# Will this change to a Trainium2 kernel pass its check?

The kernel runs 3 model parts in a row (unet, rnnt, qwen05) on the 8 cores of one Trainium2 chip. It is written with Tile and Bass and kept as a source tree under src/, which a build step joins into one file. The check builds it, runs it in the instruction-level simulator with the race detector on, and compares the outputs with a reference. The source before the change passes.

## The change

~~~diff
--- a/src/common/exchange.py
+++ b/src/common/exchange.py
@@ -8,5 +8,10 @@
     with k.tc.collective(replica_groups=ALL, shared_outs=[dst], sems=1, stream=stream) as cc:
         (recv,) = cc.sems
         inc = cc.remote_dma_broadcast_einops(dst, src, remote_sem=recv, sizes=sizes or None, **word)
-        cc.wait_inc(recv, inc, acquire=[dst])
+        if stream in ("main", "kv0", "keys0"):
+            for n in range(7):
+                cc.wait_inc(recv, inc // 8, block_collective=True)
+            cc.wait_inc(recv, inc // 8, acquire=[dst], block_collective=True)
+        else:
+            cc.wait_inc(recv, inc, acquire=[dst])
 
~~~

## Review

The diff splits one receive wait in src/common/exchange.py into eight waits of inc // 8 with block_collective=True for the streams main, kv0 and keys0. What does the whole helper look like around the hunk, and what are its arguments?

~~~text
$ cat -n src/common/exchange.py | sed -n '1,40p'
1	from src.common.shapes import CORES
2	ALL = [list(range(CORES))]
3	def gather(k, dst, src, pattern, stream="main", **sizes):
4	    _send(k, dst, src, stream, sizes, repeat=pattern)
5	def scatter(k, dst, src, pattern, stream="main", **sizes):
6	    _send(k, dst, src, stream, sizes, rearrange=pattern)
7	def _send(k, dst, src, stream, sizes, **word):
8	    with k.tc.collective(replica_groups=ALL, shared_outs=[dst], sems=1, stream=stream) as cc:
9	        (recv,) = cc.sems
10	        inc = cc.remote_dma_broadcast_einops(dst, src, remote_sem=recv, sizes=sizes or None, **word)
11	        cc.wait_inc(recv, inc, acquire=[dst])
~~~

The printed helper shows _send at lines 7-11 of src/common/exchange.py, reached from gather and scatter, with one semaphore per collective block. Which callers in src/ pass which stream?

~~~text
$ grep -rnE 'gather\(|scatter\(|collective|stream|wait_inc|exchange' src
src/qwen/layer.py:20:        k.stream.window(f"keys{l}{h}", first)
src/qwen/layer.py:27:        self.k.stream.window(f"units{l}{h}", first)
src/qwen/layer.py:29:        self.k.stream.window(f"down{l}{h}", first)
src/qwen/feed.py:1:from src.common.exchange import gather, scatter
src/qwen/feed.py:12:    gather(k, every[:], out[:].rearrange("p t n -> p (t n)"), "R p f -> S p R f", stream=f"rows_of_{h}")
src/qwen/feed.py:20:            w = k.stream[f"qwen_{name}{l}"]
src/qwen/feed.py:31:    nc, w = k.nc, k.stream[f"qwen_down{l}"]
src/qwen/feed.py:42:    scatter(k, parts[:], part[:], "R p S f -> S p R f", stream=f"parts{h}")
src/qwen/project.py:1:from src.common.exchange import gather
src/qwen/project.py:25:        project(nc, ps[:, n, :], k.stream[f"qwen_{name}{l}"], 0, xg)
src/qwen/project.py:33:    gather(k, every[:], send[:].rearrange("p n t -> p (n t)"), "R p f -> S p R f", stream=f"kv{h}")
src/qwen/project.py:44:        project(nc, ps[:, m, :], k.stream[f"qwen_q{l}"], m, xg)
src/qwen/attention.py:39:        project(nc, ps[:, m, :], k.stream[f"qwen_o{l}"], m, mix)
src/qwen/load.py:5:from src.common.stream import Load, matrix
src/schedule.py:2:from src.common.stream import Stream
src/schedule.py:13:    k.stream = Stream(k, unet_loads(k.ins) + rnnt_loads(k.ins) + qwen_loads(k.ins), WINDOWS)
src/common/output.py:1:from src.common.exchange import gather
src/common/output.py:16:        gather(self.k, self.every[:, :, :, :], self.rows[:], "R (i s) c -> S i R s c", stream="rows", s=RUN)
src/common/stream.py:29:        self.sems = [k.tc.alloc_semaphore(f"stream_{n}") for n in range(SEMS)]
src/common/exchange.py:3:def gather(k, dst, src, pattern, stream="main", **sizes):
src/common/exchange.py:4:    _send(k, dst, src, stream, sizes, repeat=pattern)
src/common/exchange.py:5:def scatter(k, dst, src, pattern, stream="main", **sizes):
src/common/exchange.py:6:    _send(k, dst, src, stream, sizes, rearrange=pattern)
src/common/exchange.py:7:def _send(k, dst, src, stream, sizes, **word):
src/common/exchange.py:8:    with k.tc.collective(replica_groups=ALL, shared_outs=[dst], sems=1, stream=stream) as cc:
src/common/exchange.py:11:        cc.wait_inc(recv, inc, acquire=[dst])
src/common/groupnorm.py:1:from src.common.exchange import gather
src/common/groupnorm.py:25:    gather(k, every[:], own[:].rearrange("p h s t -> p (h s t)"), "R p f -> S p R f")
src/common/kernel.py:4:        self.consts = self.stream = None
src/rnnt/mlp.py:10:        project(nc, ps[:, m, :], k.stream["rnnt_o"], m, trail[:, :, rows])
src/rnnt/mlp.py:36:            project(nc, ps[:, m, :], k.stream["rnnt_mup"], a * half + m, h)
src/rnnt/mlp.py:43:        project(nc, ps[:, m, :], k.stream["rnnt_mdown"], m, hid)
src/rnnt/steps.py:17:    nc, w, batches = k.nc, k.stream["rnnt_in"], []
src/rnnt/steps.py:36:                k.nc.tensor.matmul(ps[:, j, at : at + RUN], lhsT=block(k.stream["rnnt_back"], t, slot, u), rhs=state[:, t, :], start=False,
src/rnnt/load.py:4:from src.common.stream import matrix
src/unet/output.py:9:        project(nc, ps[:], k.stream["unet_o"], m, mix)
src/unet/layer.py:15:        k.stream.window("start")
src/unet/attention.py:22:            k.stream.window("values", first)
src/unet/load.py:5:from src.common.stream import matrix
src/unet/qkv.py:1:from src.common.exchange import gather
(49 lines in all)
~~~

Callers shown are feed.py:12 and :42, project.py:33, output.py:16 and groupnorm.py:25, which passes no stream and so uses main; src/unet/qkv.py imports gather, but no call in it is among the lines printed. From the call wait_inc in the diff: where do the libraries define it, block_collective and the broadcast?

~~~text
$ grep -rnE 'block_collective|def wait_inc|def remote_dma_broadcast_einops|def collective\b' lib/concourse
(library or docs, not printed)
~~~

The grep pointed to lib/concourse/tile.py line 727 for wait_inc. What does wait_inc do with the increment, with acquire and with block_collective=True, and does a sequence of partial waits accumulate?

~~~text
$ cat -n lib/concourse/tile.py | sed -n '727,806p'
(library or docs, not printed)
~~~

wait_inc declares that the semaphore will gain inc. For a block's own semaphore, block_collective=True makes it a wait that Pool executes: later sends, signals and waits of this collective stay behind it on the Pool queue until the count is reached. Collectives of another stream or of other replica groups are not kept behind it, save where they take the same semaphore. The earlier grep printed a gather without stream at src/common/groupnorm.py:25, hence main. What tiles does that gather send and receive, and which accesses follow?

~~~text
$ cat -n src/common/groupnorm.py | sed -n '1,60p'
1	from src.common.exchange import gather
2	from src.common.norm import rsqrt
3	from src.common.shapes import ALU, AX, BF16, CORES, F32, P
4	def group_matrix(k, tiles, groups, size):
5	    nc, width = k.nc, tiles * P
6	    member = k.sb("member", [groups, width], BF16)
7	    nc.gpsimd.memset(member[:], 1.0)
8	    for sign, base in ((1, 0), (-1, size - 1)):
9	        nc.gpsimd.affine_select(out=member[:], in_=member[:], pattern=[[sign, width]], compare_op=ALU.is_ge, fill=0.0,
10	                                base=base, channel_multiplier=-sign * size)
11	    out = k.sb("groups", [P, tiles, 3, P], BF16)
12	    for j in range(tiles):
13	        lo, hi = max(j - 1, 0), min(j + 2, tiles)
14	        ps = k.ps("groups_ps", [P, 3, P], bank=j % 4)
15	        part = ps[:, lo - j + 1 : hi - j + 1, :]
16	        nc.tensor.matmul(part, lhsT=member[:, j * P : (j + 1) * P], rhs=member[:, lo * P : hi * P], start=True, stop=True)
17	        nc.vector.tensor_copy(out[:, j, lo - j + 1 : hi - j + 1, :], part)
18	    return out
19	def share_sums(k, sums):
20	    nc, tiles = k.nc, sums.shape[2]
21	    own = k.sb("gn_own", [P, 2, 2, tiles], BF16)
22	    nc.vector.tensor_copy(own[:, 0], sums[:])
23	    last = nc.vector.tensor_tensor(out=own[:, 1], in0=sums[:], in1=own[:, 0], op=ALU.subtract)
24	    every = k.sb("gn_all", [P, CORES, 4 * tiles], BF16)
25	    gather(k, every[:], own[:].rearrange("p h s t -> p (h s t)"), "R p f -> S p R f")
26	    return every[:].rearrange("p r (h s t) -> p r h s t", h=2, s=2), last
27	def group_scale(k, every, groups, gain, bias, count, eps, bank):
28	    nc, tiles = k.nc, every.shape[4]
29	    ps = k.ps("gn_ps", [P, tiles, CORES, 2, 2], bank=bank)
30	    first = None
31	    for j in range(tiles):
32	        near = [i for i in (j - 1, j, j + 1) if 0 <= i < tiles]
33	        for i in near:
34	            mm = nc.tensor.matmul(ps[:, j], lhsT=groups[:, i, j - i + 1, :], rhs=every[:, :, :, :, i], start=i == near[0], stop=i == near[-1])
35	            first = first or mm
36	    tot = k.sb("gn_tot", [P, 2, tiles], F32)
37	    nc.vector.tensor_reduce(out=tot[:].rearrange("p s t -> p t s"), in_=ps[:].rearrange("p t r h s -> p t s (r h)"), axis=AX.X, op=ALU.add)
38	    s1, s2 = tot[:, 0], tot[:, 1]
39	    a, b, t = (k.sb(n, [P, tiles], F32) for n in ("gn_a", "gn_b", "gn_t"))
40	    nc.vector.scalar_tensor_tensor(out=b[:], in0=s1, scalar=-1.0 / count**2, in1=s1, op0=ALU.mult, op1=ALU.mult)
41	    nc.vector.scalar_tensor_tensor(out=b[:], in0=s2, scalar=1.0 / count, in1=b[:], op0=ALU.mult, op1=ALU.add)
42	    nc.vector.tensor_scalar(out=b[:], in0=b[:], scalar1=0.0, scalar2=eps, op0=ALU.max, op1=ALU.add)
43	    rsqrt(nc, a[:], b[:], t[:])
44	    nc.vector.tensor_tensor(out=a[:], in0=a[:], in1=gain, op=ALU.mult)
45	    nc.vector.scalar_tensor_tensor(out=b[:], in0=s1, scalar=-1.0 / count, in1=a[:], op0=ALU.mult, op1=ALU.mult)
46	    nc.vector.tensor_tensor(out=b[:], in0=b[:], in1=bias, op=ALU.add)
47	    return a, b, first, mm
~~~

Lines 19-26 of src/common/groupnorm.py show gn_own written by vector and gathered on main into gn_all, a view of which is returned; the matmuls at line 34 read the argument every of group_scale. The diff divides inc, so its size matters: where do the libraries define remote_wait_inc, the return value of the broadcast, and its lowering?

~~~text
$ grep -rnE 'remote_wait_inc|remote_sem_inc|inc_per|total_inc|data_deps_only|return inc' lib/concourse/bass.py
(library or docs, not printed)
~~~

The first grep of lib/concourse pointed to lib/concourse/tile.py line 952 for remote_dma_broadcast_einops, whose return the helper divides by 8. How much does one broadcast add to the receive semaphore, and is that a multiple of 8?

~~~text
$ cat -n lib/concourse/tile.py | sed -n '952,1031p'
(library or docs, not printed)
~~~

In lib/concourse/bass.py only lines 848-853 mention remote_wait_inc, and they delegate to super; lib/concourse/tile.py:1009 returns remote_sem_inc() of the trigger, so its size is still unknown. Where do the stubs describe these two?

~~~text
$ grep -rnE 'def remote_wait_inc|def remote_sem_inc|data_deps_only|remote_wait_inc.*(total|cumul|sum)|max.*remote_wait|remote_sem_inc' lib/concourse
(library or docs, not printed)
~~~

The grep pointed to lib/concourse/bass_core_rust.pyi line 350 for remote_wait_inc and to lib/concourse/mybir.pyi lines 1175 and 1192, which give no body for remote_sem_inc. Does the stub say whether successive increments accumulate and what the broadcast adds per peer?

~~~text
$ cat -n lib/concourse/bass_core_rust.pyi | sed -n '284,363p'
(library or docs, not printed)
~~~

The stub lines 284-363 give signatures and settle neither running totals nor increment size. The seven partial waits sit at counts below the full inc, which increments of different peers may reach in any order. What do the docs say of the race detector on partial counts, and of increments per broadcast?

~~~text
$ grep -rnE '[Ss]emaphore race|partial (count|wait)|remote_sem_inc|wait_inc|different increments|any order|ambiguous|race detector' docs
(library or docs, not printed)
~~~

The docs grep showed docs/trainium-docs/programming-models/02-tile.md lines 328-329 on where a wait_inc is traced, and nothing on partial counts. The verdict turns on how the detector treats a wait that increments of several peers can meet: what do the libraries state about that?

~~~text
$ grep -rnE '[Ss]emaphore ?[Rr]ace|SemRace|ambiguous (wait|sem|inc)|which increments?|other increments|could (also )?(be )?(satisf|met|meet)|different (sets|increments)|any (subset|of the increments)|partial (count|wait|arrival)' lib/concourse
(library or docs, not printed)
~~~

The grep pointed to lib/concourse/race_detector.pyi line 42 for the class SemaphoreRace and to a comment on mixed increments at ring_allgather_16_cores.py:720. Does the detector's stub state when a wait met by several possible sets of increments is an error?

~~~text
$ cat -n lib/concourse/race_detector.pyi | sed -n '1,80p'
(library or docs, not printed)
~~~

The stub lists SemaphoreRace as a RaceCondition at lib/concourse/race_detector.pyi:42 but those lines do not state its rule. Lowering and the size of inc also stay unread. The weighing rests on the partial counts. Does the check report the waits at these counts as a semaphore race?

## Verdict

1. The change: for main, kv0 and keys0, one wait_inc for inc becomes eight of inc // 8, each with block_collective=True. groupnorm.py:25 passes no stream, so main; project.py:33 passes kv{h}.
2. Before: exchange.py:11 declared inc once, with acquire=[dst]. By tile.py:739-746 the marker itself executed nothing; accesses of dst that the core made afterwards, among others, waited for the announced arrivals.
3. Now: by tile.py:746-749 each wait executes on Pool. Seven have no acquire; the eighth names dst. If the increments add up, it waits for 8 * (inc // 8), equal to inc only when inc divides by 8. The value of inc was not read, so a short last wait, and with it a data race on gn_all (read by the matmuls at groupnorm.py:34), stays open.
4. Deadlock: tile.py:771-773 warns of a deadlock of the group where a send of the same collective held behind the executed wait belongs to the counted set, or where a peer needs that send before it can send what is counted. In _send the broadcast at line 10 precedes the waits. The order in which this kernel's streams come on the Pool queue was not read, so this stays open, likely harmless.
5. Heaviest risk: the recv count is raised by several senders, likely in no fixed order. The old wait was for the full count. The first seven counts lie below it, so arrivals of different peers can meet them. race_detector.pyi:42 names SemaphoreRace without its rule; the detector likely reports such an executed wait.
6. Outcome: semaphore race, likely at the first partial wait on main.

Forecast: semaphore race.

## The check

~~~text
tile_stack_unet_rnnt_qwen05.py: 40 modules, 1062 lines
E   concourse.bass_interp.WorkerRaceCondition: Worker process crashed during simulation: 1 (exit code 1), 2 (exit code 1), 3 (exit code 1), 4 (exit code 1), 5 (exit code 1), 6 (exit code 1), 7 (exit code 1), 8 (exit code 1)
E   Worker 1 raised bass_rust.SemaphoreRace: Pool (I-248) waits for semaphore $122 collective_0_88 >= 2, which can be met by core 3 (I-243) (incremented it to 2) and also by core 0 (I-243) (incremented it to 4): on hardware the wait may pass after either.
E   (The other workers' errors are in this exception's `raised`, and on stderr.)
1 failed
~~~

## Finding the cause

The result answers yes: on worker 1 the race detector reports Pool (I-248) waiting for collective_0_88 >= 2, which core 3's or core 0's increment can meet. Does check.log name other waits, other semaphores or the source line of I-248?

~~~text
$ grep -rnE 'SemaphoreRace|collective_0_|I-248|I-243|exchange.py|can be met' check.log
29:bass_rust.SemaphoreRace: Pool (I-248) waits for semaphore $122 collective_0_88 >= 2, which can be met by core 3 (I-243) (incremented it to 2) and also by core 1 (I-243) (incremented it to 4): on hardware the wait may pass after either.
43:bass_rust.SemaphoreRace: Pool (I-248) waits for semaphore $122 collective_0_88 >= 2, which can be met by core 3 (I-243) (incremented it to 2) and also by core 0 (I-243) (incremented it to 4): on hardware the wait may pass after either.
57:bass_rust.SemaphoreRace: Pool (I-248) waits for semaphore $122 collective_0_88 >= 2, which can be met by core 3 (I-243) (incremented it to 2) and also by core 4 (I-243) (incremented it to 4): on hardware the wait may pass after either.
71:bass_rust.SemaphoreRace: Pool (I-248) waits for semaphore $122 collective_0_88 >= 2, which can be met by core 3 (I-243) (incremented it to 2) and also by core 7 (I-243) (incremented it to 4): on hardware the wait may pass after either.
87:bass_rust.SemaphoreRace: core 1 (I-243) increments semaphore 122:collective_0_88 from 2 to 4 and is ordered neither after Pool (I-248)'s wait for it >= 2 nor after core 3 (I-243) (incremented it to 2), which that wait counted: on hardware it may land first and be what that wait saw instead.
101:bass_rust.SemaphoreRace: Pool (I-248) waits for semaphore $122 collective_0_88 >= 2, which can be met by core 3 (I-243) (incremented it to 2) and also by core 2 (I-243) (incremented it to 12): on hardware the wait may pass after either.
115:bass_rust.SemaphoreRace: Pool (I-248) waits for semaphore $122 collective_0_88 >= 2, which can be met by core 3 (I-243) (incremented it to 2) and also by core 5 (I-243) (incremented it to 14): on hardware the wait may pass after either.
131:bass_rust.SemaphoreRace: core 3 (I-243) increments semaphore 122:collective_0_88 from 2 to 4 and is ordered neither after Pool (I-248)'s wait for it >= 2 nor after core 6 (I-243) (incremented it to 2), which that wait counted: on hardware it may land first and be what that wait saw instead.
146:E   Worker 1 raised bass_rust.SemaphoreRace: Pool (I-248) waits for semaphore $122 collective_0_88 >= 2, which can be met by core 3 (I-243) (incremented it to 2) and also by core 0 (I-243) (incremented it to 4): on hardware the wait may pass after either.
~~~

The nine matching lines of check.log (29 to 146) name one semaphore, collective_0_88, one wait, Pool (I-248) for >= 2, and the incrementing I-243 of several cores; they show no source line for I-248. Can one executed wait for the full inc keep the Pool wait and remove the partial counts?

The log names Pool (I-248) waiting for collective_0_88 >= 2, while I-243 of several cores increments that semaphore: core 3 to 2, core 0 or core 1 to 4 (check.log:43 and :29). By these messages the wait for 2 may pass after either of the two increments named; check.log:87 (core 1 against core 3) and :131 (core 3 against core 6) report the same wait from the side of the increment. src/common/exchange.py:10 is the broadcast that every core runs, and the loop of seven added by the change waits for inc // 8 with block_collective=True, which by lib/concourse/tile.py:746 executes on Pool. The first turn of that loop likely is I-248. The old line announced the whole inc, at which no sender remains outstanding, and executed nothing itself.

~~~diff
--- a/src/common/exchange.py
+++ b/src/common/exchange.py
@@ -9,9 +9,7 @@
         (recv,) = cc.sems
         inc = cc.remote_dma_broadcast_einops(dst, src, remote_sem=recv, sizes=sizes or None, **word)
         if stream in ("main", "kv0", "keys0"):
-            for n in range(7):
-                cc.wait_inc(recv, inc // 8, block_collective=True)
-            cc.wait_inc(recv, inc // 8, acquire=[dst], block_collective=True)
+            cc.wait_inc(recv, inc, acquire=[dst], block_collective=True)
         else:
             cc.wait_inc(recv, inc, acquire=[dst])
 
~~~

The check likely passes: the single Pool wait on main, kv0 and keys0 counts the full inc, so every sender's increment must have landed, and no partial count remains. The remaining risk is a deadlock from the order of the executed waits against other streams on Pool, which is unlikely.

~~~text
tile_stack_unet_rnnt_qwen05.py: 40 modules, 1060 lines
Relative error of output 0 in the simulator: 2.689e-03
Relative error of output 1 in the simulator: 3.582e-03
Relative error of output 2 in the simulator: 4.074e-03
1 passed
~~~

## Why

For main, kv0 and keys0, the change in src/common/exchange.py replaced one wait_inc for inc by eight for inc // 8 with block_collective=True. The race detector raised SemaphoreRace: Pool (I-248) waits for collective_0_88 >= 2, which core 3's increment to 2 or core 0's to 4 can meet (check.log:43), so that count does not tell whose increment arrived. With one wait_inc for the full inc and block_collective=True kept, the check passed, which points to the partial count, not the flag. The runs do not isolate the later partial counts or show which of the three streams owns collective_0_88. In these runs, splitting the wait into executed waits for parts of inc failed, while one wait_inc for the whole inc held, without the flag before the change and with it on these streams in the repair.

Read before the verdict: src/common/exchange.py:1-40, lib/concourse/tile.py:727-806, src/common/groupnorm.py:1-60, lib/concourse/tile.py:952-1031, lib/concourse/bass_core_rust.pyi:284-363, lib/concourse/race_detector.pyi:1-80.
